# Will this change to a Trainium2 kernel pass its check?

The kernel runs 3 model parts in a row (beit, dsv2, gptneo) on the 8 cores of one Trainium2 chip. It is written with Tile and Bass and kept as a source tree under src/, which a build step joins into one file. The check builds it, runs it in the instruction-level simulator with the race detector on, and compares the outputs with a reference. The source before the change passes.

## The change

~~~diff
--- a/src/beit/finish.py
+++ b/src/beit/finish.py
@@ -8,7 +8,7 @@
 def parts(t):
     return t.y0p0, t.y0p1, t.y0p2, t.y0p3
 def piece(nc, arena, c, t, s, p):
-    ls, g = first_column("beit_ls_m"), first_column("dsv2_g_a")
+    ls = first_column("beit_ls_m")
     y, part, ks = arena.bank(SUM[p], 128), (t.yall0, t.yall1, t.yall2, t.yall3)[p], slice(2 * p, 2 * p + 2)
     own = parts(t)[p]
     accumulate(nc, y, ((c.eye[:], part[:, r, :, :]) for r in range(8))).then_inc(s.pe, 1)
@@ -17,14 +17,10 @@
         last = nc.vector.scalar_tensor_tensor(own[:, k % 2, :], y[:, (k % 2) * 64:(k % 2 + 1) * 64], c.cols_a[:, ls + k:ls + k + 1],
                                               t.x1bT[:, k, :], ALU.mult, ALU.add)
     last.then_inc(s.dve, 1)
-    nc.vector.wait_ge(s.dve, 3 * p + 1)
+    nc.vector.wait_ge(s.dve, 2 * p + 1)
     nc.vector.tensor_tensor(t.sq[:, ks, :], own[:], own[:], ALU.mult).then_inc(s.dve, 1)
-    for half in range(2):
-        gains = c.cols_b[:, g + 8 * half + 2 * p:g + 8 * half + 2 * p + 2].unsqueeze(2).broadcast_to([128, 2, 64])
-        nc.vector.tensor_tensor(t.y0g[:, half, ks, :], own[:], gains, ALU.mult)
-    nc.vector.tensor_copy(t.y0T[:, :, ks, :], own[:].unsqueeze(1).broadcast_to([128, 2, 2, 64])).then_inc(s.dve, 1)
 def squares(nc, arena, c, t, s, p):
-    nc.tensor.wait_ge(s.dve, 3 * p + 2)
+    nc.tensor.wait_ge(s.dve, 2 * p + 2)
     for k in (2 * p, 2 * p + 1):
         row = nc.tensor.matmul(arena.bank(6, 64), c.ones[:], t.sq[:, k, :], start=k == 0, stop=k == 7)
         col = nc.tensor.matmul(arena.bank(7, 1, rows=64), t.sq[:, k, :], c.ones[:, 0:1], start=k == 0, stop=k == 7)
@@ -33,18 +29,16 @@
     for p in range(4):
         piece(nc, arena, c, t, s, p)
         if p:
+            latents.project(nc, arena, parts(t)[p - 1], d, s, p - 1)
             squares(nc, arena, c, t, s, p - 1)
-        if p in (1, 2):
-            latents.project(nc, arena, t, d, s, p - 1)
+    for last in latents.project(nc, arena, parts(t)[3], d, s, 3):
+        last.then_inc(s.pe, 1)
     squares(nc, arena, c, t, s, 3).then_inc(s.pe, 1)
-    latents.project(nc, arena, t, d, s, 2)
-    for last in latents.project(nc, arena, t, d, s, 3):
-        last.then_inc(s.pe, 1)
-    nc.scalar.wait_ge(s.pe, 5)
+    nc.scalar.wait_ge(s.pe, 7)
     inv_root(nc, s, 0, t.rinv[:], arena.bank(6, 64), c.eps6[:], 1.0 / 1024)
     r = d.small[0:64, 0:1]
     inv_root(nc, s, 2, r, arena.bank(7, 1, rows=64), c.eps6[0:64, :], 1.0 / 1024)
-    return 7, 4, 12, 0
+    return 7, 4, 8, 0
 def rows(nc, arena, c, t, pieces, s):
     for i, bank in enumerate(ROWS):
         tp = arena.bank16(bank)
--- a/src/beit/plan.py
+++ b/src/beit/plan.py
@@ -37,7 +37,6 @@
     "beit.ysrc2": ("down", 12288, [128, 8, 2, 64], BF16),
     "beit.ysrc3": ("down", 14336, [128, 8, 2, 64], BF16),
     "beit.hid": ("down", 24576, [128, 4, 512], BF16),
-    "beit.y0T": ("act", 11264, [128, 2, 8, 64], BF16),
     "beit.y0p0": ("act", 8192, [128, 2, 64], BF16),
     "beit.y0p1": ("act", 8448, [128, 2, 64], BF16),
     "beit.y0p2": ("act", 8704, [128, 2, 64], BF16),
@@ -47,7 +46,6 @@
     "beit.yrow2": ("raw", 27648, [128, 1024], BF16),
     "beit.yrow3": ("const", 7296, [128, 1024], BF16),
     "beit.sq": ("act", 6656, [128, 8, 64], BF16),
-    "beit.y0g": ("act", 4096, [128, 2, 8, 64], BF16),
     "beit.rinv": ("act", 7680, [128, 64], F32),
     "beit.stats": ("act", 13312, [128, 4, 2, 6], F32),
     "beit.aggr": ("act", 13504, [128, 4, 2], F32),
--- a/src/beit/stages.py
+++ b/src/beit/stages.py
@@ -16,11 +16,14 @@
         at = k.load(done, "beit.x0", "beit.lsr")
         pid = nc.sync.partition_id()
         at = stream.rows(nc, k.s, done, (*loads.own_rows(t, k.ins, pid), *dsv2_loads.own_rows(d, k.ins, pid)), [t.xown, d.kcs], at)
-        k.load(done, "dsv2.wqr", "dsv2.wg0", at)
+        at = k.load(done, "dsv2.wqr", "dsv2.wqr", at)
+        at = stream.rows(nc, k.s, done, dsv2_loads.own_tiles(d, k.ins, pid), [d.gown, d.wkvo], at)
+        k.load(done, "beit.wo", "dsv2.lift", at)
     consts.build(nc, k.c)
-    with k.tc.tile_critical(name="pid", done={(k.s.pool, 1): []}):
-        k.pid = nc.gpsimd.partition_id()
+    with k.tc.tile_critical(name="pid", done={(k.s.pool, 1): [], (k.s.dve, 1): []}):
+        k.pid, k.on_dve = nc.gpsimd.partition_id(), nc.vector.partition_id()
         nc.gpsimd.nop().then_inc(k.s.pool, 1)
+        nc.vector.nop().then_inc(k.s.dve, 1)
 def vectors(k):
     arena, c, s, t, done = k.arena, k.c, k.s, k.b, {}
     with k.tc.tile_critical(name="beit_vec", done=done):
@@ -41,15 +44,16 @@
                              t.gb, c.eye, c.flip, c.ones, c.first, c.rows_a, c.rows_b, c.eps6, *arena.banks])
 def feed_forward(k):
     nc, tc, arena, c, s, t = k.nc, k.tc, k.arena, k.c, k.s, k.b
-    land = [t.mixr, t.hall0, t.hall1, t.yall0, t.yall1, t.yall2, t.yall3, *dsv2.landing(k), k.d.rall]
-    with tc.collective(replica_groups=EVERY, shared_outs=[x[:] for x in land], sems=12) as cc:
+    land = [t.mixr, t.hall0, t.hall1, t.yall0, t.yall1, t.yall2, t.yall3, k.d.hT, k.d.rall, k.d.wkv]
+    with tc.collective(replica_groups=EVERY, shared_outs=[x[:] for x in land], sems=13) as cc:
         scatter(cc, 0, t.mixr[:], t.mixT[:], "R p (S c) -> S p R c")
-        dsv2.fold_query(k)
+        dsv2.fold(k)
+        gather(cc, 12, k.d.wkv[:], k.d.wkvs[:])
         vectors(k)
         done = {}
         with tc.tile_critical(name="beit_out", done=done):
             nc.sync.wait_ge(s.pe, 1)
-            k.load(done, "dsv2.wkvr2", "dsv2.lift")
+            k.load(done, "beit.wdn", "dsv2.wg0")
             warm(nc, arena, c, 4, 8)
             at = out_proj.project(nc, arena, c, t, s)
             warm(nc, arena, c, 4, 8)
@@ -65,7 +69,7 @@
         done = {}
         with tc.tile_critical(name="beit_mlp", done=done):
             nc.sync.wait_ge(s.pe, 1)
-            k.load(done, "beit.wdn", "dsv2.wo")
+            k.load(done, "dsv2.wo", "dsv2.wg2")
             warm(nc, arena, c, 6, 12)
             at = mlp.up(nc, arena, c, t, s)
             done[(s.pe, at[0])] = [t.wup[:], t.hall0[:], t.hall1[:]]
@@ -85,15 +89,15 @@
     with tc.tile_critical(name="beit_end", done=done):
         nc.scalar.preload_act_table_set("natural_log_exp_and_others")
         at = finish.run(nc, arena, c, t, k.d, s)
-        done.update({(s.dve, 3 * p + 1): [y[:]] for p, y in enumerate(finish.parts(t))})
+        done.update({(s.dve, 2 * p + 1): [y[:]] for p, y in enumerate(finish.parts(t))})
         done[(s.act, 2)] = [t.rinv[:]]
-        settle(done, s, at, [t.yall0, t.yall1, t.yall2, t.yall3, t.y0g, t.y0T, t.x1bT, t.sq, k.d.wkvr, k.d.small,
-                             c.eye, c.ones, c.cols_a, c.cols_b, c.eps6, *arena.banks])
+        settle(done, s, at, [t.yall0, t.yall1, t.yall2, t.yall3, t.x1bT, t.sq, k.d.wkv, k.d.small,
+                             c.eye, c.ones, c.cols_a, c.eps6, *arena.banks])
 def rows(k):
     arena, t, s, done, pieces = k.arena, k.b, k.s, {}, dsv2.landing(k)
     with k.tc.tile_critical(name="beit_rows", done=done):
         at = finish.rows(k.nc, arena, k.c, t, pieces, s)
-        settle(done, s, at, [*pieces, *finish.row_tiles(t), k.c.eye, *[arena.banks[i] for i in finish.ROWS]])
+        settle(done, s, at, [k.d.hT, *finish.row_tiles(t), k.c.eye, *[arena.banks[i] for i in finish.ROWS]])
 def output(k):
     for i, rows in enumerate(finish.row_tiles(k.b)):
         k.out(k.outs[0][i * 128:(i + 1) * 128, :], rows[:])
--- a/src/common/order.py
+++ b/src/common/order.py
@@ -1,11 +1,10 @@
 ORDER = (
     "beit.x0", "beit.x1", "beit.x2", "beit.x3", "beit.wq", "beit.wk", "beit.wv", "beit.hank0", "beit.hank1", "beit.bor", "beit.lsr",
     "dsv2.wqr", "beit.wo", "beit.wup",
-    "dsv2.cos", "dsv2.sin", "dsv2.grow",
-    "dsv2.wkvr0", "dsv2.wkvr1", "dsv2.wg0",
-    "dsv2.wkvr2", "dsv2.wkvr3", "dsv2.lift",
-    "beit.wdn", "dsv2.wo",
-    "gptneo.k0", "gptneo.k1", "dsv2.wu0",
+    "dsv2.cos", "dsv2.sin", "dsv2.grow", "dsv2.lift",
+    "beit.wdn", "dsv2.wg0",
+    "dsv2.wo", "dsv2.wg2",
+    "gptneo.k0", "gptneo.k1", "dsv2.wu0", "dsv2.wu2",
     "dsv2.wg1", "dsv2.wu1", "dsv2.sg1", "dsv2.su1", "dsv2.wd0", "dsv2.wd1", "dsv2.wd2", "dsv2.wd3",
     "gptneo.wq", "gptneo.wk", "gptneo.wv", "gptneo.v0", "gptneo.v1", "gptneo.wo",
 )
--- a/src/dsv2/attention.py
+++ b/src/dsv2/attention.py
@@ -1,11 +1,14 @@
+import concourse.bass as bass
 from concourse import mybir
 from src.common.consts import first_column
 from src.common.softmax import attend
 ALU = mybir.AluOpType
-def scale_residual(nc, c, t, s):
+def residual(nc, c, t, s, pid):
     g = first_column("dsv2_g_m")
+    nc.vector.tensor_copy(t.resid[:].unsqueeze(1), t.hT[:, bass.ds(pid % 4, 1), 2:8, :, :]).then_inc(s.dve, 1)
+    nc.vector.wait_ge(s.dve, 1)
     for m in range(2):
-        nc.vector.tensor_scalar(t.residg[:, m, :].rearrange("p (r c) -> p r c", r=6), t.resid[:, 2:8, m, :],
+        nc.vector.tensor_scalar(t.residg[:, m, :].rearrange("p (r c) -> p r c", r=6), t.resid[:, :, m, :],
                                 c.cols_b[:, g + m:g + m + 1], None, ALU.mult)
 def run(nc, arena, c, t, s, at):
     def scores(tiles):
--- a/src/dsv2/config.py
+++ b/src/dsv2/config.py
@@ -1,5 +1,5 @@
 SCALE = 0.093819419
 HID_TILES = [128] * 6 + [112]
-SPLIT = 384
+SPLIT = 256, 384
 HALVES = slice(0, 192), slice(192, 384)
 
--- a/src/dsv2/experts.py
+++ b/src/dsv2/experts.py
@@ -7,7 +7,7 @@
 ACT = mybir.ActivationFunctionType
 def half(nc, arena, t, s, w, name, bank, j, m, tokens=slice(0, 384)):
     n = HID_TILES[j]
-    for part in {0: (f"w{name}0",), 3: (f"w{name}1",), 5: (f"s{name}1",)}.get(j, ()) if m == 0 else ():
+    for part in {0: (f"w{name}0",), 2: (f"w{name}2",), 3: (f"w{name}1",), 5: (f"s{name}1",)}.get(j, ()) if m == 0 else ():
         load = NUMBER["dsv2." + part]
         nc.tensor.wait_ge(s.ring[load % RING], 16 * (load // RING + 1))
     for r in range(8):
--- a/src/dsv2/latents.py
+++ b/src/dsv2/latents.py
@@ -1,21 +1,14 @@
 from concourse import mybir
 from src.common.consts import first_column
 from src.common.norms import inv_root
-from src.common.order import NUMBER
-from src.common.sems import RING
 ALU = mybir.AluOpType
 ACT = mybir.ActivationFunctionType
-def project(nc, arena, b, t, s, p):
-    for part in (p // 2 * 2, p // 2 * 2 + 1) if p % 2 == 0 else ():
-        load = NUMBER[f"dsv2.wkvr{part}"]
-        nc.tensor.wait_ge(s.ring[load % RING], 16 * (load // RING + 1))
-    nc.tensor.wait_ge(s.dve, 3 * p + 3)
+def project(nc, arena, y0, t, s, p):
+    nc.tensor.wait_ge(s.dve, 2 * p + 1)
     last = []
     for out, cols in ((arena.bank(0, rows=64), slice(0, 512)), (arena.bank(3, 64, rows=64), slice(512, 576))):
         for k in (2 * p, 2 * p + 1):
-            for half in range(2):
-                mm = nc.tensor.matmul(out, b.y0g[:, half, k, :], t.wkvr[:, 8 * half + k, cols],
-                                      start=k == 0 and half == 0, stop=k == 7 and half == 1)
+            mm = nc.tensor.matmul(out, y0[:, k % 2, :], t.wkv[:, k, cols], start=k == 0, stop=k == 7)
         last.append(mm)
     return last
 def norm(nc, arena, c, t, s):
--- a/src/dsv2/lift.py
+++ b/src/dsv2/lift.py
@@ -1,9 +1,9 @@
 from src.common.order import NUMBER
 from src.common.pe import accumulate, empty
 from src.common.sems import RING
-from src.dsv2.attention import scale_residual
-def run(nc, arena, c, t, s):
-    scale_residual(nc, c, t, s)
+from src.dsv2.attention import residual
+def run(nc, arena, c, t, s, pid):
+    residual(nc, c, t, s, pid)
     nc.vector.tensor_copy(t.latv[:].rearrange("p k (r c) -> p k r c", r=6),
                           t.lat[:, 2:8, 0:4, :].rearrange("p r k c -> p k r c")).then_inc(s.dve, 1)
     load = NUMBER["dsv2.lift"]
@@ -13,7 +13,7 @@
         accumulate(nc, out, ((t.lift[:, k, h * 256:h * 256 + 128], t.lat[:, 2:8, k, :]) for k in range(4))).then_inc(s.pe, 1)
         nc.scalar.wait_ge(s.pe, h + 1)
         empty(nc, s, True, t.kn[:, h, :], out)
-    nc.tensor.wait_ge(s.dve, 1)
+    nc.tensor.wait_ge(s.dve, 2)
     for j in range(3):
         out = arena.bank((5, 6, 3)[j], 256)
         if j == 2:
@@ -22,5 +22,5 @@
         accumulate(nc, out, ((t.latv[:, k, j * 128:(j + 1) * 128], v[:, k, :, :]) for k in range(4))).then_inc(s.pe, 1)
         nc.vector.wait_ge(s.pe, 3 + j)
         empty(nc, s, False, t.v[:, j, :], out)
-    return 5, 2, 4, 0
+    return 5, 2, 5, 0
 
--- a/src/dsv2/loads.py
+++ b/src/dsv2/loads.py
@@ -6,13 +6,10 @@
     out = {"dsv2.wqr": (t.wqr[:], tiles(ins["dsv2_w_q"][:, :]), t.wqr),
            "dsv2.lift": (t.lift[:], tiles(ins["dsv2_w_lift"][:, :]), t.lift),
            "dsv2.wo": (t.wo[:], tiles(ins["dsv2_w_o"][:, :]), t.wo)}
-    for n, first in enumerate((0, 8, 4, 12)):
-        k = slice(first, first + 4)
-        out[f"dsv2.wkvr{n}"] = (t.wkvr[:, k, :], tiles(ins["dsv2_w_kv"][:, :])[:, k, :], t.wkvr)
     for w, name, a, b in ((t.wg, "g", "dsv2_w_gate", "dsv2_w_sg"), (t.wu, "u", "dsv2_w_up", "dsv2_w_su")):
         expert = tiles(ins[a][0, :, :])
-        out[f"dsv2.w{name}0"] = (w[:, :, 0:SPLIT], expert[:, :, 0:SPLIT], w)
-        out[f"dsv2.w{name}1"] = (w[:, :, SPLIT:704], expert[:, :, SPLIT:704], w)
+        for part, cols in (("0", slice(0, SPLIT[0])), ("2", slice(*SPLIT)), ("1", slice(SPLIT[1], 704))):
+            out[f"dsv2.w{name}{part}"] = (w[:, :, cols], expert[:, :, cols], w)
         out[f"dsv2.s{name}1"] = (w[:, :, 704:880], tiles(ins[b][:, :]), w)
     down, shared = ins["dsv2_w_down"], ins["dsv2_w_sd"]
     out["dsv2.wd0"] = (t.wd[:, 0:5, :], tiles(down[0, 0:640, :]), t.wd)
@@ -27,4 +24,9 @@
     own = bass.ds((pid * 64 + 256) % 384, 64)
     for q, name in ((0, "cos"), (3, "sin")):
         yield t.kcs[:, q * 32:(q + 1) * 32], ins["dsv2_" + name][own, :]
+def own_tiles(t, ins, pid):
+    for n in range(2):
+        rows = bass.ds(pid * 128 + 1024 * n, 128)
+        yield t.gown[:, n:n + 1], ins["dsv2_g_a"][rows].unsqueeze(1)
+        yield t.wkvo[:, n, :], ins["dsv2_w_kv"][rows, :]
 
--- a/src/dsv2/out_proj.py
+++ b/src/dsv2/out_proj.py
@@ -26,7 +26,7 @@
         for tokens in parts:
             cores = slice(tokens.start // 64, tokens.stop // 64)
             last = nc.vector.tensor_tensor(t.x2T[:, m, tokens].rearrange("p (r c) -> p r c", c=64),
-                                           where(m, tokens).rearrange("p (r c) -> p r c", c=64), t.resid[:, 2:8, m, :][:, cores, :], ALU.add)
+                                           where(m, tokens).rearrange("p (r c) -> p r c", c=64), t.resid[:, cores, m, :], ALU.add)
         last.then_inc(s.dve, 1)
         nc.vector.wait_ge(s.dve, dve + 1)
         nc.vector.tensor_tensor(t.sq[:, m, :], t.x2T[:, m, :], t.x2T[:, m, :], ALU.mult).then_inc(s.dve, 1)
--- a/src/dsv2/plan.py
+++ b/src/dsv2/plan.py
@@ -1,7 +1,9 @@
 from src.common.arena import BF16, F32
 TABLE = {
     "dsv2.wqr": ("raw", 0, [128, 16, 384], BF16),
-    "dsv2.wkvr": ("raw", 12288, [128, 16, 576], BF16),
+    "dsv2.wkv": ("raw", 12288, [128, 8, 576], BF16),
+    "dsv2.wkvo": ("raw", 21504, [128, 2, 576], BF16),
+    "dsv2.wkvs": ("raw", 23808, [128, 576], BF16),
     "dsv2.wqc": ("attn", 0, [128, 8, 512], BF16),
     "dsv2.lift": ("attn", 17408, [128, 4, 512], BF16),
     "dsv2.wo": ("attn", 21504, [128, 16, 256], BF16),
@@ -9,6 +11,9 @@
     "dsv2.wu": ("up", 0, [128, 16, 880], BF16),
     "dsv2.wd": ("down", 0, [128, 7, 2048], BF16),
     "dsv2.diag": ("act", 2048, [128, 16, 128], BF16),
+    "dsv2.down": ("act", 6144, [128, 2, 128], BF16),
+    "dsv2.gown": ("const", 9984, [128, 2], BF16),
+    "dsv2.gownf": ("const", 10016, [128, 2], F32),
     "dsv2.qtab": ("const", 3200, [128, 384], F32),
     "dsv2.cs": ("const", 4736, [128, 3, 128], BF16),
     "dsv2.kcs": ("const", 5504, [64, 128], BF16),
@@ -20,16 +25,13 @@
     "dsv2.krot": ("const", 8960, [64, 2, 64], BF16),
     "dsv2.ktmp": ("const", 9216, [64, 2, 64], F32),
     "dsv2.small": ("const", 9728, [128, 64], F32),
-    "dsv2.hT0": ("attn", 8192, [128, 8, 2, 64], BF16),
-    "dsv2.hT1": ("attn", 10240, [128, 8, 2, 64], BF16),
-    "dsv2.hT2": ("attn", 12288, [128, 8, 2, 64], BF16),
-    "dsv2.hT3": ("attn", 14336, [128, 8, 2, 64], BF16),
+    "dsv2.hT": ("attn", 8192, [128, 4, 8, 2, 64], BF16),
     "dsv2.rall": ("act", 0, [1, 8, 64], F32),
     "dsv2.rq": ("act", 2048, [128, 384], F32),
     "dsv2.lat": ("early", 8192, [128, 8, 5, 64], BF16),
     "dsv2.mix0": ("early", 13312, [128, 8, 384], BF16),
     "dsv2.mix1": ("early", 19456, [128, 8, 384], BF16),
-    "dsv2.resid": ("early", 25600, [128, 8, 2, 64], BF16),
+    "dsv2.resid": ("early", 25600, [128, 6, 2, 64], BF16),
     "dsv2.qn": ("early", 27648, [128, 2, 384], BF16),
     "dsv2.qr": ("early", 29184, [128, 2, 384], BF16),
     "dsv2.kn": ("early", 30720, [128, 2, 384], BF16),
--- a/src/dsv2/query.py
+++ b/src/dsv2/query.py
@@ -3,7 +3,7 @@
 ALU = mybir.AluOpType
 BANKS = (4, 1, 2, 7)
 def piece(nc, arena, t, p, outputs=range(4)):
-    h = (t.hT0, t.hT1, t.hT2, t.hT3)[p]
+    h = t.hT[:, p, :, :, :]
     for n in outputs:
         for k in range(2):
             mm = nc.tensor.matmul(arena.bank(BANKS[n], 384), t.wqc[:, 2 * p + k, n * 128:(n + 1) * 128], h[:, 2:8, k, :],
--- a/src/dsv2/stages.py
+++ b/src/dsv2/stages.py
@@ -7,14 +7,11 @@
 from src.common.warm import warm
 from src.dsv2 import attention as mix
 from src.dsv2.config import HALVES
-from src.dsv2.start import landing
 from src.dsv2 import down as out_sums, experts as hidden, finish as total, latents, lift, out_proj, query
 from src.gptneo import stages as gptneo
 def attention(k):
-    nc, tc, arena, c, s, t, b = k.nc, k.tc, k.arena, k.c, k.s, k.d, k.b
-    hT = landing(k)
-    with tc.collective(replica_groups=EVERY, shared_outs=[x[:] for x in (t.resid, t.lat, t.mix0, t.mix1)], sems=4) as cc:
-        scatter(cc, 2, beit.flat(t.resid), b.y0T[:].rearrange("p d (s k) c -> p (d s) (k c)", k=2))
+    nc, tc, arena, c, s, t = k.nc, k.tc, k.arena, k.c, k.s, k.d
+    with tc.collective(replica_groups=EVERY, shared_outs=[x[:] for x in (t.lat, t.mix0, t.mix1)], sems=3) as cc:
         done = {}
         with tc.tile_critical(name="dsv2_entry", done=done):
             nc.sync.wait_ge(s.pe, 3)
@@ -28,16 +25,16 @@
             at = query.roots(nc, arena, c, t, s, at)
             done[(s.dve, at[2])] = [arena.banks[3][:]]
             at = query.last_piece(nc, arena, t, s, at)
-            settle(done, s, at, [t.wqc, t.latn, t.ktmp, t.krot, t.kcs, t.small, *hT, t.rall, t.rq, t.qn, t.qr, t.qtab,
+            settle(done, s, at, [t.wqc, t.latn, t.ktmp, t.krot, t.kcs, t.small, t.hT, t.rall, t.rq, t.qn, t.qr, t.qtab,
                                  c.eye, c.ones32, c.cols_b, c.eps6, *[arena.banks[i] for i in (1, 2, 4, 7)]])
-        gather(cc, 3, beit.flat(t.lat), t.lsrc[:].rearrange("p k c -> p (k c)"))
+        gather(cc, 2, beit.flat(t.lat), t.lsrc[:].rearrange("p k c -> p (k c)"))
         beit.rows(k)
         done = {}
         with tc.tile_critical(name="dsv2_mix", done=done):
-            at = lift.run(nc, arena, c, t, s)
+            at = lift.run(nc, arena, c, t, s, k.on_dve)
             at, first = mix.run(nc, arena, c, t, s, at)
             done[(s.act, first)] = [t.mixs0[:]]
-            settle(done, s, at, [t.lat, t.latv, t.lift, t.kn, t.v, t.qn, t.qr, t.p, t.pt, t.small, t.mixs1, t.resid, t.residg,
+            settle(done, s, at, [t.lat, t.latv, t.lift, t.kn, t.v, t.qn, t.qr, t.p, t.pt, t.small, t.mixs1, t.hT, t.resid, t.residg,
                                  c.eye, c.mask, c.cols_b, *arena.banks])
         for h, (dst, src) in enumerate(((t.mix0, t.mixs0), (t.mix1, t.mixs1))):
             gather(cc, h, dst[:], src[:])
--- a/src/dsv2/start.py
+++ b/src/dsv2/start.py
@@ -1,7 +1,11 @@
 from src.common.sems import settle
 from src.dsv2 import config, weights
-def fold_query(k):
+def fold(k):
     s, t, done = k.s, k.d, {}
+    with k.tc.tile_critical(name="dsv2_fold", done=done):
+        at = weights.fold_own(k.nc, k.arena, k.c, t, s, (0, 0, 0, 0))
+        settle(done, s, at, [t.gown, t.gownf, t.down, t.wkvo, t.wkvs, k.c.eye, k.arena.banks[3], k.arena.banks[7]])
+    done = {}
     with k.tc.tile_critical(name="dsv2_fold_q", done=done):
         at = weights.fold_query(k.nc, k.arena, k.c, t, s)
         settle(done, s, at, [t.diag, t.wqr, t.wqc, k.c.eye, k.c.cols_b, *[k.arena.banks[i] for i in (0, 1, 2, 6)]])
@@ -11,5 +15,5 @@
         at = weights.tables(k.nc, k.arena, k.c, t, s, config.SCALE)
         settle(done, s, at, [t.cs, t.cst, t.kcs, t.grow, t.gates, t.qtab, k.c.eye, k.c.ones, k.arena.banks[1], k.arena.banks[7]])
 def landing(k):
-    return k.d.hT0, k.d.hT1, k.d.hT2, k.d.hT3
+    return [k.d.hT[:, p, :, :, :] for p in range(4)]
 
--- a/src/dsv2/weights.py
+++ b/src/dsv2/weights.py
@@ -1,7 +1,7 @@
 from concourse import mybir
 from src.common.consts import first_column
 from src.common.order import NUMBER
-from src.common.pe import empty, turn
+from src.common.pe import accumulate, empty, turn
 from src.common.sems import RING
 ALU = mybir.AluOpType
 def diagonals(nc, c, t, s):
@@ -30,6 +30,24 @@
     nc.vector.tensor_copy(w[:, :, :, 192:224], w[:, :, :, 160:192])
     nc.vector.tensor_copy(w[:, :, :, 224:256], w[:, :, :, 128:160]).then_inc(s.dve, 1)
     return 8, 4, 13, 0
+def fold_own(nc, arena, c, t, s, at):
+    pe, act, dve, pool = at
+    nc.vector.wait_ge(s.rows, 128)
+    nc.vector.tensor_copy(t.gownf[:], t.gown[:]).then_inc(s.dve, 1)
+    nc.vector.wait_ge(s.dve, dve + 1)
+    for n in range(2):
+        last = nc.vector.tensor_scalar(t.down[:, n, :], c.eye[:], t.gownf[:, n:n + 1], None, ALU.mult)
+    last.then_inc(s.dve, 1)
+    nc.tensor.wait_ge(s.rows, 128)
+    nc.tensor.wait_ge(s.dve, dve + 2)
+    for bank, cols in ((7, slice(0, 512)), (3, slice(512, 576))):
+        out = arena.bank(bank, cols.stop - cols.start)
+        accumulate(nc, out, ((t.down[:, n, :], t.wkvo[:, n, cols]) for n in range(2))).then_inc(s.pe, 1)
+    nc.scalar.wait_ge(s.pe, pe + 1)
+    empty(nc, s, True, t.wkvs[:, 0:512], arena.bank(7))
+    nc.vector.wait_ge(s.pe, pe + 2)
+    empty(nc, s, False, t.wkvs[:, 512:576], arena.bank(3, 64))
+    return pe + 2, act + 1, dve + 3, pool
 def tables(nc, arena, c, t, s, scale):
     for name, engine in (("grow", nc.tensor), ("cos", nc.vector), ("sin", nc.vector)):
         load = NUMBER["dsv2." + name]
~~~

## Review

The change moves weight folding ahead, replaces four hT tiles by one and renumbers the loads. How does src/beit/stages.py order the row loads, ring loads, collectives and critical sections before the change?

~~~text
$ cat -n src/beit/stages.py | sed -n '1,80p'
1	from src.beit import attention as mix
2	from src.beit import finish, loads, mlp, norm_in, out_proj, qkv
3	from src.common import consts, stream
4	from src.common.exchange import EVERY, gather, scatter
5	from src.common.sems import settle
6	from src.common.warm import warm
7	from src.dsv2 import loads as dsv2_loads
8	from src.dsv2 import start as dsv2
9	def flat(x):
10	    return x[:].rearrange("p r k c -> p r (k c)")
11	def start(k):
12	    nc, t, d = k.nc, k.b, k.d
13	    nc.scalar.preload_act_table_set("natural_log_exp_and_others")
14	    done = {}
15	    with k.tc.tile_critical(name="loads_in", done=done):
16	        at = k.load(done, "beit.x0", "beit.lsr")
17	        pid = nc.sync.partition_id()
18	        at = stream.rows(nc, k.s, done, (*loads.own_rows(t, k.ins, pid), *dsv2_loads.own_rows(d, k.ins, pid)), [t.xown, d.kcs], at)
19	        k.load(done, "dsv2.wqr", "dsv2.wg0", at)
20	    consts.build(nc, k.c)
21	    with k.tc.tile_critical(name="pid", done={(k.s.pool, 1): []}):
22	        k.pid = nc.gpsimd.partition_id()
23	        nc.gpsimd.nop().then_inc(k.s.pool, 1)
24	def vectors(k):
25	    arena, c, s, t, done = k.arena, k.c, k.s, k.b, {}
26	    with k.tc.tile_critical(name="beit_vec", done=done):
27	        at = out_proj.vectors(k.nc, arena, c, t, s)
28	        settle(done, s, at, [t.lsa, t.lsr, t.bls, c.cols_a, c.ones, arena.banks[3]])
29	def attention(k):
30	    nc, tc, arena, c, s, t = k.nc, k.tc, k.arena, k.c, k.s, k.b
31	    done = {}
32	    with tc.tile_critical(name="beit_in", done=done):
33	        warm(nc, arena, c, 5, 12)
34	        consts.load_first(nc, c, s, k.ins)
35	        consts.load_columns(nc, c, s, k.ins)
36	        at = norm_in.run(nc, arena, c, t, s)
37	        done.update({(s.dve, at[2] + 1): [c.cols_a[:]], (s.dve, at[2] + 3): [c.cols_b[:]]})
38	        at = qkv.run(nc, arena, c, t, s, at)
39	        at = mix.run(nc, arena, c, t, s, at)
40	        settle(done, s, at, [t.x, t.h, t.hT, t.stats, t.aggr, t.small, t.wq, t.wk, t.wv, t.qT, t.kT, t.v, t.p, t.pt, t.mixT, t.hank,
41	                             t.gb, c.eye, c.flip, c.ones, c.first, c.rows_a, c.rows_b, c.eps6, *arena.banks])
42	def feed_forward(k):
43	    nc, tc, arena, c, s, t = k.nc, k.tc, k.arena, k.c, k.s, k.b
44	    land = [t.mixr, t.hall0, t.hall1, t.yall0, t.yall1, t.yall2, t.yall3, *dsv2.landing(k), k.d.rall]
45	    with tc.collective(replica_groups=EVERY, shared_outs=[x[:] for x in land], sems=12) as cc:
46	        scatter(cc, 0, t.mixr[:], t.mixT[:], "R p (S c) -> S p R c")
47	        dsv2.fold_query(k)
48	        vectors(k)
49	        done = {}
50	        with tc.tile_critical(name="beit_out", done=done):
51	            nc.sync.wait_ge(s.pe, 1)
52	            k.load(done, "dsv2.wkvr2", "dsv2.lift")
53	            warm(nc, arena, c, 4, 8)
54	            at = out_proj.project(nc, arena, c, t, s)
55	            warm(nc, arena, c, 4, 8)
56	            at = out_proj.norm(nc, arena, c, t, s, at)
57	            done[(s.act, at[1])] = [t.hs0[:]]
58	            done[(s.dve, at[2])] = [t.hs1[:]]
59	            at = out_proj.turn_residual(nc, arena, c, t, s, at)
60	            settle(done, s, at, [t.mixr, t.wo, t.lsa, t.xown, t.bor, t.x1, t.stats, t.aggr, t.small, t.hn, t.x1bT, t.bls, c.eye, c.eye32, c.halves, c.ones,
61	                                 c.cols_a, c.eps6, *[arena.banks[i] for i in (0, 2, 3, 4, 5, 7)]])
62	        for p in range(2):
63	            gather(cc, 1 + p, flat((t.hall0, t.hall1)[p]), (t.hs0, t.hs1)[p][:].rearrange("p k c -> p (k c)"))
64	        dsv2.tables(k)
65	        done = {}
66	        with tc.tile_critical(name="beit_mlp", done=done):
67	            nc.sync.wait_ge(s.pe, 1)
68	            k.load(done, "beit.wdn", "dsv2.wo")
69	            warm(nc, arena, c, 6, 12)
70	            at = mlp.up(nc, arena, c, t, s)
71	            done[(s.pe, at[0])] = [t.wup[:], t.hall0[:], t.hall1[:]]
72	            at = mlp.down(nc, arena, t, s, at)
73	            for p, y in enumerate((t.ysrc0, t.ysrc1, t.ysrc2, t.ysrc3)):
74	                done.setdefault((s.act, at[1] - 6 + 2 * p), []).append(y[:])
75	            settle(done, s, at, [t.wdn, t.hid, c.cols_a, c.ones, c.eye, *arena.banks])
76	        for p in range(4):
77	            scatter(cc, 3 + p, flat((t.yall0, t.yall1, t.yall2, t.yall3)[p]), flat((t.ysrc0, t.ysrc1, t.ysrc2, t.ysrc3)[p]))
78	        last_sums(k)
79	        for p, (dst, src) in enumerate(zip(dsv2.landing(k), finish.parts(t))):
80	            gather(cc, 7 + p, flat(dst), src[:].rearrange("p k c -> p (k c)"))
~~~

src/beit/stages.py imports stream from src.common and sends the own rows through stream.rows. What do all the lines of src/common/stream.py say about ring waits and row counts?

~~~text
$ grep -rnE . src/common/stream.py
1:from src.common.order import NUMBER, ORDER
2:from src.common.sems import RING
3:def issue(nc, s, loads, done, first, last, at=0):
4:    numbers = range(NUMBER[first], NUMBER[last] + 1)
5:    for i, n in enumerate(numbers):
6:        dst, src, tensor = loads[ORDER[n]]
7:        if n >= RING:
8:            nc.sync.wait_ge(s.ring[n % RING], 16 * (n // RING))
9:        nc.sync.dma_start(dst, src).then_inc(s.ring[n % RING], 16)
10:        nc.sync.nop().then_inc(s.sp, 1)
11:        done[(s.sp, at + i + 1)] = [tensor[:]]
12:    return at + len(numbers)
13:def rows(nc, s, done, pairs, tensors, at):
14:    for dst, src in pairs:
15:        nc.sync.dma_start(dst, src).then_inc(s.rows, 16)
16:    nc.sync.nop().then_inc(s.sp, 1)
17:    done[(s.sp, at + 1)] = [x[:] for x in tensors]
18:    return at + 1
~~~

The result shows that stream.rows adds 16 to s.rows per transfer and that loads beyond RING wait for the ring. The change adds four more transfers on s.rows, so earlier waits on it may be met by others. Who waits on s.rows and s.ring in src/?

~~~text
$ grep -rnE 's\.rows|s\.ring|own_rows|RING|def settle|\.sp\b' src
src/gptneo/attention.py:3:from src.common.sems import RING
src/gptneo/attention.py:29:        nc.tensor.wait_ge(s.ring[load % RING], 16 * (load // RING + 1))
src/gptneo/weights.py:3:from src.common.sems import RING
src/gptneo/weights.py:7:    nc.tensor.wait_ge(s.ring[load % RING], 16 * (load // RING + 1))
src/gptneo/out_proj.py:5:from src.common.sems import RING
src/gptneo/out_proj.py:12:    nc.tensor.wait_ge(s.ring[load % RING], 16 * (load // RING + 1))
src/gptneo/qkv.py:4:from src.common.sems import RING
src/gptneo/qkv.py:10:    nc.tensor.wait_ge(s.ring[load % RING], 16 * (load // RING + 1))
src/common/stream.py:2:from src.common.sems import RING
src/common/stream.py:7:        if n >= RING:
src/common/stream.py:8:            nc.sync.wait_ge(s.ring[n % RING], 16 * (n // RING))
src/common/stream.py:9:        nc.sync.dma_start(dst, src).then_inc(s.ring[n % RING], 16)
src/common/stream.py:10:        nc.sync.nop().then_inc(s.sp, 1)
src/common/stream.py:11:        done[(s.sp, at + i + 1)] = [tensor[:]]
src/common/stream.py:15:        nc.sync.dma_start(dst, src).then_inc(s.rows, 16)
src/common/stream.py:16:    nc.sync.nop().then_inc(s.sp, 1)
src/common/stream.py:17:    done[(s.sp, at + 1)] = [x[:] for x in tensors]
src/common/sems.py:1:RING = 24
src/common/sems.py:4:        self.pe, self.act, self.dve, self.pool, self.sp = (tc.alloc_semaphore(n) for n in ("pe", "act", "dve", "pool", "sp"))
src/common/sems.py:8:        self.ring = [tc.alloc_semaphore(f"ring{i}") for i in range(RING)]
src/common/sems.py:9:def settle(done, s, at, tensors):
src/beit/stages.py:18:        at = stream.rows(nc, k.s, done, (*loads.own_rows(t, k.ins, pid), *dsv2_loads.own_rows(d, k.ins, pid)), [t.xown, d.kcs], at)
src/beit/norm_in.py:4:from src.common.sems import RING
src/beit/norm_in.py:12:    nc.vector.wait_ge(s.ring[load % RING], 16 * (load // RING + 1))
src/beit/mlp.py:5:from src.common.sems import RING
src/beit/mlp.py:11:    nc.tensor.wait_ge(s.ring[load % RING], 16 * (load // RING + 1))
src/beit/mlp.py:28:    nc.tensor.wait_ge(s.ring[load % RING], 16 * (load // RING + 1))
src/beit/attention.py:5:from src.common.sems import RING
src/beit/attention.py:13:        nc.tensor.wait_ge(s.ring[n % RING], 16 * (n // RING + 1))
src/beit/out_proj.py:7:from src.common.sems import RING
src/beit/out_proj.py:17:        nc.tensor.wait_ge(s.ring[load % RING], 16 * (load // RING + 1))
src/beit/out_proj.py:25:    nc.tensor.wait_ge(s.ring[load % RING], 16 * (load // RING + 1))
src/beit/out_proj.py:33:    nc.vector.wait_ge(s.rows, 64)
src/beit/loads.py:18:def own_rows(t, ins, pid):
src/beit/qkv.py:7:from src.common.sems import RING
src/beit/qkv.py:14:        nc.tensor.wait_ge(s.ring[n % RING], 16 * (n // RING + 1))
src/beit/qkv.py:37:        nc.tensor.wait_ge(s.ring[load % RING], 16 * (load // RING + 1))
src/dsv2/down.py:5:from src.common.sems import RING
src/dsv2/down.py:12:        nc.tensor.wait_ge(s.ring[load % RING], 16 * (load // RING + 1))
src/dsv2/experts.py:4:from src.common.sems import RING
(52 lines in all)
~~~

The grep printed 40 of 52 lines; it shows a wait for 64 on s.rows at src/beit/out_proj.py line 33, and RING is 24. The change gives the old places of dsv2.lift at attn 17408 and of dsv2.hT0 to dsv2.hT3 from attn 8192. The load of dsv2.lift moves to the first section, that of beit.wdn to beit_out. Which tiles in src/beit/plan.py share those bytes?

~~~text
$ cat -n src/beit/plan.py | sed -n '1,57p'
1	from src.common.arena import BF16, F32
2	TABLE = {
3	    "beit.wq": ("early", 0, [128, 8, 128], BF16),
4	    "beit.wk": ("early", 2048, [128, 8, 128], BF16),
5	    "beit.wv": ("early", 4096, [128, 8, 128], BF16),
6	    "beit.wo": ("early", 6144, [128, 8, 1024], BF16),
7	    "beit.wup": ("early", 22528, [128, 8, 512], BF16),
8	    "beit.wdn": ("early", 30720, [128, 4, 1024], BF16),
9	    "beit.hank": ("early", 38912, [128, 2, 896], BF16),
10	    "beit.x": ("down", 0, [128, 4, 1024], BF16),
11	    "beit.h": ("down", 8192, [128, 4, 1024], BF16),
12	    "beit.hT": ("down", 16384, [128, 8, 512], BF16),
13	    "beit.qT": ("down", 24576, [128, 512], BF16),
14	    "beit.kT": ("down", 25600, [128, 512], BF16),
15	    "beit.v": ("down", 26624, [128, 4, 128], BF16),
16	    "beit.mixT": ("down", 27648, [128, 512], BF16),
17	    "beit.pt": ("down", 8192, [128, 2, 4, 512], BF16),
18	    "beit.p": ("act", 2048, [128, 3, 512], BF16),
19	    "beit.x1": ("down", 16384, [128, 512], F32),
20	    "beit.hn": ("down", 18432, [128, 512], BF16),
21	    "beit.xown": ("up", 0, [128, 512], BF16),
22	    "beit.lsa": ("up", 1024, [128, 512], BF16),
23	    "beit.bor": ("up", 2048, [1, 1024], BF16),
24	    "beit.lsr": ("up", 4096, [1, 1024], BF16),
25	    "beit.hs0": ("act", 8192, [128, 4, 64], BF16),
26	    "beit.hs1": ("act", 8704, [128, 4, 64], BF16),
27	    "beit.x1bT": ("act", 9216, [128, 8, 64], F32),
28	    "beit.hall0": ("up", 10240, [128, 8, 4, 64], BF16),
29	    "beit.hall1": ("up", 14336, [128, 8, 4, 64], BF16),
30	    "beit.yall0": ("up", 18432, [128, 8, 2, 64], BF16),
31	    "beit.yall1": ("up", 20480, [128, 8, 2, 64], BF16),
32	    "beit.yall2": ("up", 22528, [128, 8, 2, 64], BF16),
33	    "beit.yall3": ("up", 24576, [128, 8, 2, 64], BF16),
34	    "beit.mixr": ("up", 26624, [128, 8, 64], BF16),
35	    "beit.ysrc0": ("down", 8192, [128, 8, 2, 64], BF16),
36	    "beit.ysrc1": ("down", 10240, [128, 8, 2, 64], BF16),
37	    "beit.ysrc2": ("down", 12288, [128, 8, 2, 64], BF16),
38	    "beit.ysrc3": ("down", 14336, [128, 8, 2, 64], BF16),
39	    "beit.hid": ("down", 24576, [128, 4, 512], BF16),
40	    "beit.y0T": ("act", 11264, [128, 2, 8, 64], BF16),
41	    "beit.y0p0": ("act", 8192, [128, 2, 64], BF16),
42	    "beit.y0p1": ("act", 8448, [128, 2, 64], BF16),
43	    "beit.y0p2": ("act", 8704, [128, 2, 64], BF16),
44	    "beit.y0p3": ("act", 8960, [128, 2, 64], BF16),
45	    "beit.yrow0": ("act", 8448, [128, 1024], BF16),
46	    "beit.yrow1": ("act", 10496, [128, 1024], BF16),
47	    "beit.yrow2": ("raw", 27648, [128, 1024], BF16),
48	    "beit.yrow3": ("const", 7296, [128, 1024], BF16),
49	    "beit.sq": ("act", 6656, [128, 8, 64], BF16),
50	    "beit.y0g": ("act", 4096, [128, 2, 8, 64], BF16),
51	    "beit.rinv": ("act", 7680, [128, 64], F32),
52	    "beit.stats": ("act", 13312, [128, 4, 2, 6], F32),
53	    "beit.aggr": ("act", 13504, [128, 4, 2], F32),
54	    "beit.small": ("act", 13568, [128, 64], F32),
55	    "beit.gb": ("act", 13856, [128, 2, 8], F32),
56	    "beit.bls": ("act", 13824, [128, 8], F32),
57	}
~~~

Among beit tiles in early, beit.wdn is alone on bytes 30720 to 38911, and no beit tile is in attn. Outside src/beit/out_proj.py line 33, which lines of src/dsv2 wait on s.rows or on the ring?

~~~text
$ grep -rnE 's\.rows|s\.ring\[|SPLIT|wkvr|y0T|y0g|kcs|resid\b|scale_residual|fold_query|hT[0-3]?\b' src/dsv2
src/dsv2/stages.py:15:    hT = landing(k)
src/dsv2/stages.py:16:    with tc.collective(replica_groups=EVERY, shared_outs=[x[:] for x in (t.resid, t.lat, t.mix0, t.mix1)], sems=4) as cc:
src/dsv2/stages.py:17:        scatter(cc, 2, beit.flat(t.resid), b.y0T[:].rearrange("p d (s k) c -> p (d s) (k c)", k=2))
src/dsv2/stages.py:31:            settle(done, s, at, [t.wqc, t.latn, t.ktmp, t.krot, t.kcs, t.small, *hT, t.rall, t.rq, t.qn, t.qr, t.qtab,
src/dsv2/stages.py:40:            settle(done, s, at, [t.lat, t.latv, t.lift, t.kn, t.v, t.qn, t.qr, t.p, t.pt, t.small, t.mixs1, t.resid, t.residg,
src/dsv2/stages.py:54:            settle(done, s, at, [t.wo, t.mix0, t.mix1, t.resid, t.residg, t.sq, t.ssrow, c.ones, c.eye, c.cols_b,
src/dsv2/down.py:12:        nc.tensor.wait_ge(s.ring[load % RING], 16 * (load // RING + 1))
src/dsv2/experts.py:12:        nc.tensor.wait_ge(s.ring[load % RING], 16 * (load // RING + 1))
src/dsv2/query.py:6:    h = (t.hT0, t.hT1, t.hT2, t.hT3)[p]
src/dsv2/latents.py:10:        load = NUMBER[f"dsv2.wkvr{part}"]
src/dsv2/latents.py:11:        nc.tensor.wait_ge(s.ring[load % RING], 16 * (load // RING + 1))
src/dsv2/latents.py:17:                mm = nc.tensor.matmul(out, b.y0g[:, half, k, :], t.wkvr[:, 8 * half + k, cols],
src/dsv2/latents.py:28:    nc.vector.scalar_tensor_tensor(t.ktmp[:, 0, :], rot, root, t.kcs[:, 0:64], ALU.mult, ALU.mult)
src/dsv2/latents.py:29:    nc.vector.scalar_tensor_tensor(t.ktmp[:, 1, 0:32], rot[:, 32:64], root, t.kcs[:, 64:96], ALU.mult, ALU.mult)
src/dsv2/latents.py:30:    nc.vector.scalar_tensor_tensor(t.ktmp[:, 1, 32:64], rot[:, 0:32], root, t.kcs[:, 96:128], ALU.mult, ALU.mult).then_inc(s.dve, 1)
src/dsv2/config.py:3:SPLIT = 384
src/dsv2/start.py:3:def fold_query(k):
src/dsv2/start.py:6:        at = weights.fold_query(k.nc, k.arena, k.c, t, s)
src/dsv2/start.py:12:        settle(done, s, at, [t.cs, t.cst, t.kcs, t.grow, t.gates, t.qtab, k.c.eye, k.c.ones, k.arena.banks[1], k.arena.banks[7]])
src/dsv2/start.py:14:    return k.d.hT0, k.d.hT1, k.d.hT2, k.d.hT3
src/dsv2/plan.py:4:    "dsv2.wkvr": ("raw", 12288, [128, 16, 576], BF16),
src/dsv2/plan.py:14:    "dsv2.kcs": ("const", 5504, [64, 128], BF16),
src/dsv2/plan.py:23:    "dsv2.hT0": ("attn", 8192, [128, 8, 2, 64], BF16),
src/dsv2/plan.py:24:    "dsv2.hT1": ("attn", 10240, [128, 8, 2, 64], BF16),
src/dsv2/plan.py:25:    "dsv2.hT2": ("attn", 12288, [128, 8, 2, 64], BF16),
src/dsv2/plan.py:26:    "dsv2.hT3": ("attn", 14336, [128, 8, 2, 64], BF16),
src/dsv2/plan.py:32:    "dsv2.resid": ("early", 25600, [128, 8, 2, 64], BF16),
src/dsv2/lift.py:4:from src.dsv2.attention import scale_residual
src/dsv2/lift.py:6:    scale_residual(nc, c, t, s)
src/dsv2/lift.py:10:    nc.tensor.wait_ge(s.ring[load % RING], 16 * (load // RING + 1))
src/dsv2/attention.py:5:def scale_residual(nc, c, t, s):
src/dsv2/attention.py:8:        nc.vector.tensor_scalar(t.residg[:, m, :].rearrange("p (r c) -> p r c", r=6), t.resid[:, 2:8, m, :],
src/dsv2/weights.py:14:def fold_query(nc, arena, c, t, s):
src/dsv2/weights.py:16:    nc.tensor.wait_ge(s.ring[load % RING], 16 * (load // RING + 1))
src/dsv2/weights.py:36:        engine.wait_ge(s.ring[load % RING], 16 * (load // RING + 1))
src/dsv2/weights.py:43:    nc.vector.wait_ge(s.rows, 64)
src/dsv2/weights.py:44:    nc.vector.tensor_copy(t.kcs[:, 32:64], t.kcs[:, 0:32])
src/dsv2/weights.py:45:    nc.vector.tensor_scalar(t.kcs[:, 64:96], t.kcs[:, 96:128], -1.0, None, ALU.mult)
src/dsv2/out_proj.py:12:    nc.tensor.wait_ge(s.ring[load % RING], 16 * (load // RING + 1))
src/dsv2/out_proj.py:29:                                           where(m, tokens).rearrange("p (r c) -> p r c", c=64), t.resid[:, 2:8, m, :][:, cores, :], ALU.add)
(45 lines in all)
~~~

Both remaining waits for 64 on s.rows, at src/dsv2/weights.py line 43 and src/beit/out_proj.py line 33, stand on the vector engine, where fold_own first waits for 128. Which ranges of loads do src/dsv2/stages.py sections issue, and does dsv2.wu2 fall in one?

~~~text
$ cat -n src/dsv2/stages.py | sed -n '12,85p'
12	from src.gptneo import stages as gptneo
13	def attention(k):
14	    nc, tc, arena, c, s, t, b = k.nc, k.tc, k.arena, k.c, k.s, k.d, k.b
15	    hT = landing(k)
16	    with tc.collective(replica_groups=EVERY, shared_outs=[x[:] for x in (t.resid, t.lat, t.mix0, t.mix1)], sems=4) as cc:
17	        scatter(cc, 2, beit.flat(t.resid), b.y0T[:].rearrange("p d (s k) c -> p (d s) (k c)", k=2))
18	        done = {}
19	        with tc.tile_critical(name="dsv2_entry", done=done):
20	            nc.sync.wait_ge(s.pe, 3)
21	            k.load(done, "gptneo.k0", "dsv2.wu0")
22	            at = latents.norm(nc, arena, c, t, s)
23	            query.piece(nc, arena, t, 0)
24	            query.piece(nc, arena, t, 1)
25	            at = latents.turn(nc, arena, c, t, s, at)
26	            done[(s.dve, at[2])] = [t.lsrc[:], arena.banks[0][:], arena.banks[5][:]]
27	            query.piece(nc, arena, t, 2)
28	            at = query.roots(nc, arena, c, t, s, at)
29	            done[(s.dve, at[2])] = [arena.banks[3][:]]
30	            at = query.last_piece(nc, arena, t, s, at)
31	            settle(done, s, at, [t.wqc, t.latn, t.ktmp, t.krot, t.kcs, t.small, *hT, t.rall, t.rq, t.qn, t.qr, t.qtab,
32	                                 c.eye, c.ones32, c.cols_b, c.eps6, *[arena.banks[i] for i in (1, 2, 4, 7)]])
33	        gather(cc, 3, beit.flat(t.lat), t.lsrc[:].rearrange("p k c -> p (k c)"))
34	        beit.rows(k)
35	        done = {}
36	        with tc.tile_critical(name="dsv2_mix", done=done):
37	            at = lift.run(nc, arena, c, t, s)
38	            at, first = mix.run(nc, arena, c, t, s, at)
39	            done[(s.act, first)] = [t.mixs0[:]]
40	            settle(done, s, at, [t.lat, t.latv, t.lift, t.kn, t.v, t.qn, t.qr, t.p, t.pt, t.small, t.mixs1, t.resid, t.residg,
41	                                 c.eye, c.mask, c.cols_b, *arena.banks])
42	        for h, (dst, src) in enumerate(((t.mix0, t.mixs0), (t.mix1, t.mixs1))):
43	            gather(cc, h, dst[:], src[:])
44	        for h in range(2):
45	            gptneo.keys(k, h)
46	def experts(k):
47	    nc, tc, arena, c, s, t = k.nc, k.tc, k.arena, k.c, k.s, k.d
48	    with tc.collective(replica_groups=EVERY, shared_outs=[x[:] for x in (t.xg0, t.xg1, t.ssall)], sems=4) as cc:
49	        done = {}
50	        with tc.tile_critical(name="dsv2_out", done=done):
51	            warm(nc, arena, c, 3, 3)
52	            at = out_proj.run(nc, arena, c, t, s)
53	            done.update({(s.dve, 1): [t.xgs0[:]], (s.dve, 2): [t.xgs1[:]], (s.dve, 5): [t.xgs2[:]], (s.dve, 7): [t.x2T[:]]})
54	            settle(done, s, at, [t.wo, t.mix0, t.mix1, t.resid, t.residg, t.sq, t.ssrow, c.ones, c.eye, c.cols_b,
55	                                 *[arena.banks[i] for i in (0, 1, 2, 3, 4)]])
56	        for i, tokens in enumerate(HALVES):
57	            gather(cc, i, t.xg0[:, :, tokens], (t.xgs0, t.xgs1)[i][:])
58	        gather(cc, 2, t.xg1[:], t.xgs2[:])
59	        gather(cc, 3, t.ssall[:], t.ssrow[:], "R p c -> S (R p) c")
60	    done = {}
61	    with tc.tile_critical(name="dsv2_x2rows", done=done):
62	        at = total.residual_rows(nc, arena, c, t, s)
63	        settle(done, s, at, [t.x2T, t.x2n, c.eye32, arena.banks[5], arena.banks[6]])
64	    done = {}
65	    with tc.tile_critical(name="dsv2_up", done=done):
66	        nc.sync.wait_ge(s.pe, 1)
67	        k.load(done, "dsv2.wg1", "gptneo.wo")
68	        warm(nc, arena, c, 7, 8)
69	        at = hidden.up(nc, arena, c, t, s)
70	        settle(done, s, at, [t.xg0, t.xg1, t.wg, t.wu, t.ssall, t.rst, t.rstg, t.gates, t.t1, t.t2, t.sil, t.hid, c.ones, c.eye, c.ones32,
71	                             c.eps6, *[arena.banks[i] for i in (0, 1, 2, 3, 4, 7)]])
72	@contextmanager
73	def sums(k):
74	    t, g = k.d, k.g
75	    land = [t.yall0, t.yall1, t.y16all, t.y1all0, t.y1all1, t.y1all2, g.oall]
76	    with k.tc.collective(replica_groups=EVERY, shared_outs=[x[:] for x in land], sems=9) as cc:
77	        yield cc
78	def last_tokens(k, cc):
79	    nc, arena, s, t = k.nc, k.arena, k.s, k.d
80	    done = {}
81	    with k.tc.tile_critical(name="dsv2_last", done=done):
82	        nc.vector.clobber_nop([nc.vector.lower_ap(x[:]) for x in beit_rows(k.b)])
83	        at = out_sums.last_tokens(nc, arena, t, s, k.pid)
84	        done[(s.pe, 1)] = [t.hid[:], t.wd[:]]
85	        settle(done, s, at, [t.x2T, t.y16s, *beit_rows(k.b), arena.banks[4]])
~~~

Line 21 of src/dsv2/stages.py loads gptneo.k0 to dsv2.wu0 and line 67 begins at dsv2.wg1; no hunk of the change covers either, and the new order puts dsv2.wu2 between them. Which lines of src/ call a load, and does another one take dsv2.wu2?

~~~text
$ grep -rnE '\.load\(|stream\.issue|NUMBER\[|NUMBER =|NUMBER:' src
src/gptneo/attention.py:28:    for load in (NUMBER["gptneo.v0"], NUMBER["gptneo.v1"]):
src/gptneo/weights.py:6:    load = NUMBER[f"gptneo.k{h}"]
src/gptneo/out_proj.py:11:    load = NUMBER["gptneo.wo"]
src/gptneo/qkv.py:9:    w, load = getattr(t, name), NUMBER["gptneo." + name]
src/schedule.py:24:        return stream.issue(self.nc, self.s, self.loads, done, first, last, at)
src/common/stream.py:4:    numbers = range(NUMBER[first], NUMBER[last] + 1)
src/common/order.py:12:NUMBER = {name: n for n, name in enumerate(ORDER)}
src/beit/stages.py:16:        at = k.load(done, "beit.x0", "beit.lsr")
src/beit/stages.py:19:        k.load(done, "dsv2.wqr", "dsv2.wg0", at)
src/beit/stages.py:52:            k.load(done, "dsv2.wkvr2", "dsv2.lift")
src/beit/stages.py:68:            k.load(done, "beit.wdn", "dsv2.wo")
src/beit/norm_in.py:11:    load, var, rstd = NUMBER[f"beit.x{i}"], t.aggr[:, i, 1:2], t.small[:, i:i + 1]
src/beit/mlp.py:10:    load = NUMBER["beit.wup"]
src/beit/mlp.py:27:    load = NUMBER["beit.wdn"]
src/beit/attention.py:12:    for n in (NUMBER["beit.hank0"], NUMBER["beit.hank1"]):
src/beit/out_proj.py:16:    for load in (NUMBER["beit.bor"], NUMBER["beit.lsr"]):
src/beit/out_proj.py:24:    load = NUMBER["beit.wo"]
src/beit/qkv.py:13:    for n in (NUMBER["beit.wq"], NUMBER["beit.wk"]):
src/beit/qkv.py:36:        load = NUMBER["beit.wv"]
src/dsv2/stages.py:21:            k.load(done, "gptneo.k0", "dsv2.wu0")
src/dsv2/stages.py:67:        k.load(done, "dsv2.wg1", "gptneo.wo")
src/dsv2/down.py:11:        load = NUMBER["dsv2." + part]
src/dsv2/experts.py:11:        load = NUMBER["dsv2." + part]
src/dsv2/latents.py:10:        load = NUMBER[f"dsv2.wkvr{part}"]
src/dsv2/lift.py:9:    load = NUMBER["dsv2.lift"]
src/dsv2/weights.py:15:    load = NUMBER["dsv2.wqr"]
src/dsv2/weights.py:35:        load = NUMBER["dsv2." + name]
src/dsv2/out_proj.py:11:    load = NUMBER["dsv2.wo"]
~~~

The waits in src/dsv2/experts.py line 12 were seen only in a grep and in the change's hunk. Do the lines of half and its callers run the changed wait for dsv2.wu2 on the tensor engine for tile j equal to 2?

~~~text
$ cat -n src/dsv2/experts.py | sed -n '1,56p'
1	from concourse import mybir
2	from src.common.norms import inv_root
3	from src.common.order import NUMBER
4	from src.common.sems import RING
5	from src.dsv2.config import HALVES, HID_TILES
6	ALU = mybir.AluOpType
7	ACT = mybir.ActivationFunctionType
8	def half(nc, arena, t, s, w, name, bank, j, m, tokens=slice(0, 384)):
9	    n = HID_TILES[j]
10	    for part in {0: (f"w{name}0",), 3: (f"w{name}1",), 5: (f"s{name}1",)}.get(j, ()) if m == 0 else ():
11	        load = NUMBER["dsv2." + part]
12	        nc.tensor.wait_ge(s.ring[load % RING], 16 * (load // RING + 1))
13	    for r in range(8):
14	        mm = nc.tensor.matmul(arena.bank(bank, 384, rows=n)[:, tokens], w[:, 2 * r + m, j * 128:j * 128 + n], (t.xg0, t.xg1)[m][:, r, tokens],
15	                              start=m == 0 and r == 0 and tokens.start == 0, stop=m == 1 and r == 7)
16	    return mm
17	def inverse_root(nc, arena, c, t, s):
18	    ss = arena.bank(4, 384)
19	    nc.tensor.matmul(ss, c.ones32[0:8, :], t.ssall[:], start=True, stop=True).then_inc(s.pe, 1)
20	    nc.scalar.wait_ge(s.pe, 3)
21	    inv_root(nc, s, 0, t.rst[:], ss, c.eps6[:], 1.0 / 2048)
22	    nc.vector.wait_ge(s.act, 2)
23	    for i in range(2):
24	        nc.vector.tensor_tensor(t.rstg[:, i, :], t.rst[:], t.gates[:, i, :], ALU.mult).then_inc(s.dve, 1)
25	def up(nc, arena, c, t, s):
26	    for tokens in HALVES:
27	        for j in range(2):
28	            half(nc, arena, t, s, t.wg, "g", j, j, 0, tokens)
29	            half(nc, arena, t, s, t.wu, "u", 2 + j, j, 0, tokens)
30	    for j, n in enumerate(HID_TILES):
31	        b = j % 2
32	        if j >= 2:
33	            nc.tensor.wait_ge(s.dve, 3 * (j - 2) + 3)
34	            half(nc, arena, t, s, t.wg, "g", b, j, 0)
35	        half(nc, arena, t, s, t.wg, "g", b, j, 1).then_inc(s.pe, 1)
36	        if j >= 2:
37	            nc.tensor.wait_ge(s.dve, 3 * (j - 2) + 4)
38	            half(nc, arena, t, s, t.wu, "u", 2 + b, j, 0)
39	        half(nc, arena, t, s, t.wu, "u", 2 + b, j, 1).then_inc(s.pe, 1)
40	        if j == 0:
41	            inverse_root(nc, arena, c, t, s)
42	        of_gate, of_up = (1, 2) if j == 0 else (2 * j + 2, 2 * j + 3)
43	        t1, t2, sil = t.t1[0:n, b, :], t.t2[0:n, b, :], t.sil[0:n, b, :]
44	        scale = t.rst[0:n, :] if j == 6 else t.rstg[0:n, 1 if j == 5 else 0, :]
45	        nc.vector.wait_ge(s.pe, of_gate)
46	        if j == 0:
47	            nc.vector.wait_ge(s.dve, 2)
48	        nc.vector.tensor_tensor(t1, arena.bank(b, 384, rows=n), t.rst[0:n, :], ALU.mult).then_inc(s.dve, 1)
49	        nc.scalar.wait_ge(s.dve, 3 * j + 3)
50	        nc.scalar.activation(sil, t1, ACT.Silu).then_inc(s.act, 1)
51	        nc.vector.wait_ge(s.pe, of_up)
52	        nc.vector.tensor_tensor(t2, arena.bank(2 + b, 384, rows=n), scale, ALU.mult).then_inc(s.dve, 1)
53	        nc.vector.wait_ge(s.act, j + 3)
54	        nc.vector.wait_ge(s.dve, 3 * j + 4)
55	        nc.vector.tensor_tensor(t.hid[0:n, j, :], t2, sil, ALU.mult).then_inc(s.dve, 1)
56	    return 15, 9, 23, 0
~~~

The complete list of load calls holds no range with dsv2.wu2 in it, since line 21 ends at dsv2.wu0 and line 67 starts at dsv2.wg1, and lines 36 to 38 of experts.py reach the wait at j equal to 2. Could something fail earlier: which counts, banks and waits does src/dsv2/weights.py use?

~~~text
$ cat -n src/dsv2/weights.py | sed -n '1,56p'
1	from concourse import mybir
2	from src.common.consts import first_column
3	from src.common.order import NUMBER
4	from src.common.pe import empty, turn
5	from src.common.sems import RING
6	ALU = mybir.AluOpType
7	def diagonals(nc, c, t, s):
8	    g = first_column("dsv2_g_a")
9	    for k in range(8):
10	        for j in (k, 8 + k):
11	            d = nc.vector.tensor_scalar(t.diag[:, j, :], c.eye[:], c.cols_b[:, g + j:g + j + 1], None, ALU.mult)
12	        d.then_inc(s.dve, 1)
13	    return 0, 0, 8, 0
14	def fold_query(nc, arena, c, t, s):
15	    load = NUMBER["dsv2.wqr"]
16	    nc.tensor.wait_ge(s.ring[load % RING], 16 * (load // RING + 1))
17	    diagonals(nc, c, t, s)
18	    for k in range(8):
19	        out = arena.bank((0, 2, 1, 6)[k % 4], 384)
20	        if k >= 4:
21	            nc.tensor.wait_ge((s.act, s.dve)[k % 2], k // 2 - 1 + 8 * (k % 2))
22	        nc.tensor.wait_ge(s.dve, k + 1)
23	        nc.tensor.matmul(out, t.diag[:, k, :], t.wqr[:, k, :], start=True, stop=False)
24	        nc.tensor.matmul(out, t.diag[:, 8 + k, :], t.wqr[:, 8 + k, :], start=False, stop=True).then_inc(s.pe, 1)
25	        (nc.scalar, nc.vector)[k % 2].wait_ge(s.pe, k + 1)
26	        empty(nc, s, k % 2 == 0, t.wqc[:, k, :].rearrange("p (h c) -> p h c", h=2)[:, :, 0:192], out.rearrange("p (h c) -> p h c", h=2))
27	    w = t.wqc[:, :, :].rearrange("p k (h c) -> p k h c", h=2)
28	    nc.vector.wait_ge(s.act, 4)
29	    nc.vector.wait_ge(s.dve, 12)
30	    nc.vector.tensor_copy(w[:, :, :, 192:224], w[:, :, :, 160:192])
31	    nc.vector.tensor_copy(w[:, :, :, 224:256], w[:, :, :, 128:160]).then_inc(s.dve, 1)
32	    return 8, 4, 13, 0
33	def tables(nc, arena, c, t, s, scale):
34	    for name, engine in (("grow", nc.tensor), ("cos", nc.vector), ("sin", nc.vector)):
35	        load = NUMBER["dsv2." + name]
36	        engine.wait_ge(s.ring[load % RING], 16 * (load // RING + 1))
37	    gates = arena.bank(1, 384)
38	    nc.tensor.matmul(gates, c.ones[0:1, :], t.grow[:], start=True, stop=True).then_inc(s.pe, 1)
39	    cos, sin = (t.cst[:, n, :].rearrange("p (i c) -> p i c", i=3) for n in range(2))
40	    nc.vector.tensor_copy(t.cs[:, :, 0:64].rearrange("p i (d c) -> p i d c", d=2), cos.unsqueeze(2).broadcast_to([128, 3, 2, 32]))
41	    nc.vector.tensor_copy(t.cs[:, :, 96:128], sin)
42	    nc.vector.tensor_scalar(t.cs[:, :, 64:96], sin, -1.0, None, ALU.mult).then_inc(s.dve, 1)
43	    nc.vector.wait_ge(s.rows, 64)
44	    nc.vector.tensor_copy(t.kcs[:, 32:64], t.kcs[:, 0:32])
45	    nc.vector.tensor_scalar(t.kcs[:, 64:96], t.kcs[:, 96:128], -1.0, None, ALU.mult)
46	    nc.vector.memset(t.gates[64:128, 1, :], 1.0)
47	    out = arena.bank16(7)
48	    nc.tensor.wait_ge(s.dve, 1)
49	    turn(nc, out, (t.cs[:, i, :] for i in range(3)), c.eye).then_inc(s.pe, 1)
50	    nc.vector.wait_ge(s.pe, 1)
51	    nc.vector.tensor_copy(t.gates[:, 0, :], gates)
52	    nc.vector.tensor_copy(t.gates[0:64, 1, :], gates[0:64, :])
53	    nc.vector.wait_ge(s.pe, 2)
54	    nc.vector.tensor_scalar(t.qtab[:].rearrange("c (p i) -> c i p", i=3), out[:, 0:384].rearrange("c (i p) -> c i p", i=3),
55	                            scale, None, ALU.mult).then_inc(s.dve, 1)
56	    return 2, 0, 2, 0
~~~

fold_own adds two PE, one ACT and three DVE increments by the change's own lines, and its return matches; both old waits for 64 come later on DVE in program order. The changed piece and run of src/beit/finish.py are printed in the change, while the row writes that reuse y0p bytes are not. Which engines write the row tiles in src/beit/finish.py, and behind which waits?

~~~text
$ cat -n src/beit/finish.py | sed -n '1,59p'
1	from concourse import mybir
2	from src.common.consts import first_column
3	from src.common.norms import inv_root
4	from src.common.pe import accumulate, empty
5	from src.dsv2 import latents
6	ALU = mybir.AluOpType
7	SUM, ROWS = (1, 2, 4, 5), (6, 0, 5, 3)
8	def parts(t):
9	    return t.y0p0, t.y0p1, t.y0p2, t.y0p3
10	def piece(nc, arena, c, t, s, p):
11	    ls, g = first_column("beit_ls_m"), first_column("dsv2_g_a")
12	    y, part, ks = arena.bank(SUM[p], 128), (t.yall0, t.yall1, t.yall2, t.yall3)[p], slice(2 * p, 2 * p + 2)
13	    own = parts(t)[p]
14	    accumulate(nc, y, ((c.eye[:], part[:, r, :, :]) for r in range(8))).then_inc(s.pe, 1)
15	    nc.vector.wait_ge(s.pe, p + 1)
16	    for k in (2 * p, 2 * p + 1):
17	        last = nc.vector.scalar_tensor_tensor(own[:, k % 2, :], y[:, (k % 2) * 64:(k % 2 + 1) * 64], c.cols_a[:, ls + k:ls + k + 1],
18	                                              t.x1bT[:, k, :], ALU.mult, ALU.add)
19	    last.then_inc(s.dve, 1)
20	    nc.vector.wait_ge(s.dve, 3 * p + 1)
21	    nc.vector.tensor_tensor(t.sq[:, ks, :], own[:], own[:], ALU.mult).then_inc(s.dve, 1)
22	    for half in range(2):
23	        gains = c.cols_b[:, g + 8 * half + 2 * p:g + 8 * half + 2 * p + 2].unsqueeze(2).broadcast_to([128, 2, 64])
24	        nc.vector.tensor_tensor(t.y0g[:, half, ks, :], own[:], gains, ALU.mult)
25	    nc.vector.tensor_copy(t.y0T[:, :, ks, :], own[:].unsqueeze(1).broadcast_to([128, 2, 2, 64])).then_inc(s.dve, 1)
26	def squares(nc, arena, c, t, s, p):
27	    nc.tensor.wait_ge(s.dve, 3 * p + 2)
28	    for k in (2 * p, 2 * p + 1):
29	        row = nc.tensor.matmul(arena.bank(6, 64), c.ones[:], t.sq[:, k, :], start=k == 0, stop=k == 7)
30	        col = nc.tensor.matmul(arena.bank(7, 1, rows=64), t.sq[:, k, :], c.ones[:, 0:1], start=k == 0, stop=k == 7)
31	    return col
32	def run(nc, arena, c, t, d, s):
33	    for p in range(4):
34	        piece(nc, arena, c, t, s, p)
35	        if p:
36	            squares(nc, arena, c, t, s, p - 1)
37	        if p in (1, 2):
38	            latents.project(nc, arena, t, d, s, p - 1)
39	    squares(nc, arena, c, t, s, 3).then_inc(s.pe, 1)
40	    latents.project(nc, arena, t, d, s, 2)
41	    for last in latents.project(nc, arena, t, d, s, 3):
42	        last.then_inc(s.pe, 1)
43	    nc.scalar.wait_ge(s.pe, 5)
44	    inv_root(nc, s, 0, t.rinv[:], arena.bank(6, 64), c.eps6[:], 1.0 / 1024)
45	    r = d.small[0:64, 0:1]
46	    inv_root(nc, s, 2, r, arena.bank(7, 1, rows=64), c.eps6[0:64, :], 1.0 / 1024)
47	    return 7, 4, 12, 0
48	def rows(nc, arena, c, t, pieces, s):
49	    for i, bank in enumerate(ROWS):
50	        tp = arena.bank16(bank)
51	        for k in range(8):
52	            for r in range(2):
53	                last = nc.tensor.transpose(tp[64 * r:64 * r + 64, k * 128:(k + 1) * 128], pieces[k // 2][:, 2 * i + r, k % 2, :], c.eye[:])
54	        last.then_inc(s.pe, 1)
55	        (nc.scalar if i == 1 else nc.vector).wait_ge(s.pe, i + 1)
56	        empty(nc, s, i == 1, row_tiles(t)[i][:], tp)
57	    return 4, 1, 3, 0
58	def row_tiles(t):
59	    return t.yrow0, t.yrow1, t.yrow2, t.yrow3
~~~

Row tiles are written by DVE and ACT behind PE transposes that follow the projections on PE. Does the changed kernel stop at the wait for dsv2.wu2?

## Verdict

1. The change splits wg0 and wu0, which held columns 0 to 384, at column 256, inserts dsv2.wg2 and dsv2.wu2 in ORDER, and makes half in src/dsv2/experts.py wait for part 2 at j=2, m=0.
2. Before, line 21 of src/dsv2/stages.py loaded gptneo.k0 to dsv2.wu0 and line 67 dsv2.wg1 to gptneo.wo, adjacent ranges. Neither line is in a hunk. Now dsv2.wu2 lies between them. The complete grep for load calls and the change's other ranges show no range with dsv2.wu2; dsv2.wg2 is loaded in beit_mlp.
3. In the new ORDER dsv2.wu2 is number 25: ring 25 % 24 = 1, threshold 16 * (25 // 24 + 1) = 32. Load 1, beit.x1, adds 16; the list has 40 entries, so no third load exists for this ring. PE waits in dsv2_up (lines 36 to 38) for ever, and DVE, at line 51, for PE.
4. s.rows: fold_own's wait for 128 precedes both DVE waits for 64 (weights.py 43, out_proj.py 33); this is open, likely harmless.
5. Memory: wdn (early 30720) and lift (attn 17408) meet no beit tile; down follows diag at 6144.
6. beit_end: four sums, two projections, one square give PE 7. PE reads of y0p precede the transposes that yrow0's writer awaits (finish.py 53 to 56).
7. Step 3 weighs most: deadlock.

Forecast: deadlock.

## The check

~~~text
tile_stack_beit_dsv2_gptneo.py: 47 modules, 1739 lines
E   concourse.bass_interp.DeadlockException: Deadlock detected!
Core 4 deadlocked waiting for Sem101 (pe), sem=115 is_ge 124 in I-4021
Core 4 deadlocked waiting for Sem111 (ring1), sem=16 is_ge 32 in I-1933
Core 4 deadlocked waiting for Sem101 (pe), sem=115 is_ge 116 in I-1954
Core 4 deadlocked waiting for Sem103 (dve), sem=146 is_ge 149 in I-1997
Core 4 deadlocked waiting for Sem101 (pe), sem=115 is_ge 125 in I-4071
(cores stuck: [0, 1, 2, 3, 4, 5, 6, 7]; every core's waits and its program are in check.log)
1 failed
~~~

## Finding the cause

The run stopped with ring1 at 16 against a wait for 32, alongside pe and dve waits, on all eight cores, so the answer deadlock is confirmed. Which load ranges stand in the changed src/, and does one of them now hold dsv2.wu2?

~~~text
$ grep -rnE '\.load\(done|dsv2\.wu2|"dsv2\.wu0"' src
src/common/order.py:7:    "gptneo.k0", "gptneo.k1", "dsv2.wu0", "dsv2.wu2",
src/beit/stages.py:16:        at = k.load(done, "beit.x0", "beit.lsr")
src/beit/stages.py:19:        at = k.load(done, "dsv2.wqr", "dsv2.wqr", at)
src/beit/stages.py:21:        k.load(done, "beit.wo", "dsv2.lift", at)
src/beit/stages.py:56:            k.load(done, "beit.wdn", "dsv2.wg0")
src/beit/stages.py:72:            k.load(done, "dsv2.wo", "dsv2.wg2")
src/dsv2/stages.py:18:            k.load(done, "gptneo.k0", "dsv2.wu0")
src/dsv2/stages.py:64:        k.load(done, "dsv2.wg1", "gptneo.wo")
~~~

The message names I-1933 as the wait on ring1 with the value 32 that stays at 16. What does check.log give for I-1933, I-1954 and I-1997?

~~~text
$ grep -rnE 'I-1933\b|I-1954\b|I-1997\b' check.log
18: Core 4 deadlocked waiting for Sem111 (ring1), sem=16 is_ge 32 in instruction I-1933
19: Core 4 deadlocked waiting for Sem101 (pe), sem=115 is_ge 116 in instruction I-1954
20: Core 4 deadlocked waiting for Sem103 (dve), sem=146 is_ge 149 in instruction I-1997
1005: Core 7 deadlocked waiting for Sem111 (ring1), sem=16 is_ge 32 in instruction I-1933
1006: Core 7 deadlocked waiting for Sem101 (pe), sem=115 is_ge 116 in instruction I-1954
1007: Core 7 deadlocked waiting for Sem103 (dve), sem=146 is_ge 149 in instruction I-1997
1281: Core 5 deadlocked waiting for Sem111 (ring1), sem=16 is_ge 32 in instruction I-1933
1282: Core 5 deadlocked waiting for Sem101 (pe), sem=115 is_ge 116 in instruction I-1954
1283: Core 5 deadlocked waiting for Sem103 (dve), sem=146 is_ge 149 in instruction I-1997
1343: Core 6 deadlocked waiting for Sem111 (ring1), sem=16 is_ge 32 in instruction I-1933
1344: Core 6 deadlocked waiting for Sem101 (pe), sem=115 is_ge 116 in instruction I-1954
1345: Core 6 deadlocked waiting for Sem103 (dve), sem=146 is_ge 149 in instruction I-1997
1512: Core 3 deadlocked waiting for Sem111 (ring1), sem=16 is_ge 32 in instruction I-1933
1513: Core 3 deadlocked waiting for Sem101 (pe), sem=115 is_ge 116 in instruction I-1954
1514: Core 3 deadlocked waiting for Sem103 (dve), sem=146 is_ge 149 in instruction I-1997
1850: Core 0 deadlocked waiting for Sem111 (ring1), sem=16 is_ge 32 in instruction I-1933
1851: Core 0 deadlocked waiting for Sem101 (pe), sem=115 is_ge 116 in instruction I-1954
1852: Core 0 deadlocked waiting for Sem103 (dve), sem=146 is_ge 149 in instruction I-1997
1994: Core 1 deadlocked waiting for Sem111 (ring1), sem=16 is_ge 32 in instruction I-1933
1995: Core 1 deadlocked waiting for Sem101 (pe), sem=115 is_ge 116 in instruction I-1954
1996: Core 1 deadlocked waiting for Sem103 (dve), sem=146 is_ge 149 in instruction I-1997
(48 lines in all)
~~~

The lines shown have I-1933 waiting for ring1 at 32 with ring1 at 16, and the complete grep for load calls shows no range that holds dsv2.wu2. Does the check pass once the range in dsv2_entry ends at dsv2.wu2?

I-1933 fits half in src/dsv2/experts.py for "u", j=2, m=0, which the change makes wait for dsv2.wu2. In the new ORDER dsv2.wu2 is number 25, so ring 25 % 24 = 1 and the wait is 16 * (25 // 24 + 1) = 32. Load 1, beit.x1, gave the 16. The complete grep shows line 18 of src/dsv2/stages.py ending its range at dsv2.wu0 and line 64 starting at dsv2.wg1, so no load issues number 25. I-1954 waits for pe and I-1997 for dve, which fits the waits of DVE at line 51 and of ACT at line 49 of src/dsv2/experts.py. The change split dsv2.wu0 and added dsv2.wu2 to ORDER without extending line 18.

~~~diff
--- a/src/dsv2/stages.py
+++ b/src/dsv2/stages.py
@@ -15,7 +15,7 @@
         done = {}
         with tc.tile_critical(name="dsv2_entry", done=done):
             nc.sync.wait_ge(s.pe, 3)
-            k.load(done, "gptneo.k0", "dsv2.wu0")
+            k.load(done, "gptneo.k0", "dsv2.wu2")
             at = latents.norm(nc, arena, c, t, s)
             query.piece(nc, arena, t, 0)
             query.piece(nc, arena, t, 1)
~~~

The load of dsv2.wu2 is then issued in dsv2_entry right after dsv2.wu0, ring1 should reach 32, and the tensor engine should pass the wait in dsv2_up. The kernel likely runs to its end and passes, since no other missing load stands in the list and the output shown named no race before that point.

~~~text
tile_stack_beit_dsv2_gptneo.py: 47 modules, 1739 lines
Relative error of output 0 in the simulator: 3.510e-03
Relative error of output 1 in the simulator: 5.940e-03
Relative error of output 2 in the simulator: 6.601e-03
1 passed
~~~

## Why

The change splits dsv2.wu0 in two and puts dsv2.wu2 into ORDER in src/common/order.py as number 25, between dsv2.wu0 and dsv2.wg1. In src/dsv2/experts.py, half then makes PE wait, for "u" at j=2, m=0, until ring1 reaches 32. The range in dsv2_entry of src/dsv2/stages.py still ended at dsv2.wu0 and the one in dsv2_up began at dsv2.wg1, so nothing issued dsv2.wu2. Ring1 stayed at 16, and the first run deadlocked with I-1933 waiting for 32. Ending the dsv2_entry range at dsv2.wu2 was the only edit, and that version passed.

Here the kernel stopped when an awaited name in ORDER lay between two load ranges, and passed when, as before the change, the ranges together held every name in ORDER.

Read before the verdict: src/beit/stages.py:1-80, src/beit/plan.py:1-57, src/dsv2/stages.py:12-85, src/dsv2/experts.py:1-56, src/dsv2/weights.py:1-56, src/beit/finish.py:1-59.
